# Will this change to a Trainium2 kernel pass its check?

The kernel runs 3 model parts in a row (bertl, olmo1, exaone) on the 8 cores of one Trainium2 chip. It is written with Tile and Bass and kept as a source tree under src/, which a build step joins into one file. The check builds it, runs it in the instruction-level simulator with the race detector on, and compares the outputs with a reference. The source before the change passes.

## The change

~~~diff
--- a/src/common/arena.py
+++ b/src/common/arena.py
@@ -127,6 +127,8 @@
     "gate3": (78336, [128, 4, 16], F32),
     "one_row": (67712, [1, 128], F32),
 }
+def share(k, a, b):
+    return k.span[a][0] < k.span[b][1] and k.span[b][0] < k.span[a][1]
 def place(k):
     nc = k.nc
     base = (nc.sbuf_base + 31) // 32 * 32
@@ -139,5 +141,6 @@
             for n in shape[1:]:
                 size *= n
             assert start + at + size <= end, name
+            k.span[name] = (start + at, start + at + size)
             k.t[name] = nc.alloc_sbuf_tensor_at(name, shape, dtype, offset=base + start + at)
 
--- a/src/common/kit.py
+++ b/src/common/kit.py
@@ -9,7 +9,7 @@
         self.tc, self.nc, self.ins, self.outs = tc, tc.nc, ins, outs
         self.pe, self.act, self.dve = tc.nc.tensor, tc.nc.scalar, tc.nc.vector
         self.pool, self.sp = tc.nc.gpsimd, tc.nc.sync
-        self.t, self.dram, self.named = {}, {}, {}
+        self.t, self.span, self.dram, self.named = {}, {}, {}, {}
     def sem(self, name):
         if name not in self.named:
             self.named[name] = self.tc.alloc_semaphore(name, fresh=name.startswith("r_"))
--- a/src/exaone/ffn.py
+++ b/src/exaone/ffn.py
@@ -1,5 +1,5 @@
 from src.common.banks import work
-from src.common.kit import ACT, ALU
+from src.common.kit import ACT, ALU, EXP_LN
 from src.common.stream import fetched, rows_view, slot
 from src.exaone import plan
 from src.order import base
@@ -20,6 +20,7 @@
     ps = k.bank[b][:, :128].rearrange("p (z i b) -> p z i b", z=2, i=4)
     k.act.wait_ge(k.ready[b], r + 1)
     k.act.activation(k.t["gate3"][:], ps[:, 0], ACT.Silu).then_inc(k.sem("e_gate"))
+    k.act.preload_act_table_set(EXP_LN)
     k.dve.wait_ge(k.sem("e_gate"), 1)
     k.dve.tensor_tensor(k.t["hid3"][:], k.t["gate3"][:], ps[:, 1], ALU.mult).then_inc(k.free[b])
 
--- a/src/exaone/project_out.py
+++ b/src/exaone/project_out.py
@@ -1,7 +1,7 @@
 from src.common.banks import emptied, filled, work
 from src.common.norms import rsqrt
 from src.common.exchange import ARRIVED, gather
-from src.common.kit import ACT, ALU, X, over_tiles, over_tokens
+from src.common.kit import ACT, ALU, EXP_LN, X, over_tiles, over_tokens
 from src.common.stream import fetched, rows_view, slot
 from src.exaone import plan
 from src.exaone.config import EPS, GA
@@ -57,6 +57,7 @@
     k.dve.tensor_tensor(t3[:], t3[:], over_tokens(k.t["e_vec"][:, gain : gain + 16], 16), ALU.mult).then_inc(k.sem("e_t3"))
     k.dve.wait_ge(k.sem("e_t3"), nth + 1)
 def sum_attention(k):
+    k.act.preload_act_table_set(EXP_LN)
     summed(k, "x31", k.t["o3e"], "r_e_o", 0)
 def sum_ffn(k):
     summed(k, "fin", k.t["d3e"], "r_e_d", 1)
--- a/src/exaone/query.py
+++ b/src/exaone/query.py
@@ -1,7 +1,7 @@
 from src.common.banks import emptied, filled, work
 from src.common.exchange import ARRIVED, gather
 from src.common.norms import rsqrt
-from src.common.kit import ACT, ALU, over_tiles
+from src.common.kit import ACT, ALU, EXP_LN, over_tiles
 from src.common.stream import fetched, rows_view, slot
 from src.exaone import plan
 from src.exaone.config import EPS
@@ -47,6 +47,7 @@
     k.pe.wait_ge(k.sem("e_sq"), 1)
     k.pe.wait_ge(k.free[b], r)
     k.pe.matmul(k.bank[b][:, :48], k.t["mean64"][:], k.t["qf_sq"][:], start=True, stop=True).then_inc(k.ready[b])
+    k.act.preload_act_table_set(EXP_LN)
     rsqrt(k, k.bank[b][:, :48], root[:, 0], root[:, 1], k.t["eps"][:, EPS : EPS + 1], (k.ready[b], r + 1), k.free[b], (k.free[b], r + 1), k.sem("e_root"))
     k.dve.wait_ge(k.sem("e_root"), 1)
     k.dve.tensor_tensor(qf, qf, root[:, 1], ALU.mult).then_inc(k.sem("e_qf"))
--- a/src/exaone/softmax.py
+++ b/src/exaone/softmax.py
@@ -1,5 +1,5 @@
 from src.common.banks import emptied, filled, half_words, hold, turn, work
-from src.common.kit import ACT, ALU, X
+from src.common.kit import ACT, ALU, EXP_LN, X
 from src.exaone.config import SCALE
 from src.order import base
 MAX, BIAS, SUM0, SUM1, NEW, TOTAL, INV = range(7)
@@ -25,6 +25,7 @@
     k.dve.wait_ge(k.sem("e_soft"), 1)
     k.dve.wait_ge(k.ready[new], rn + 1)
     k.dve.tensor_scalar(col(k, BIAS), col(k, MAX), k.bank[new][:64, :1], -SCALE, ALU.max, ALU.mult).then_inc(k.sem("e_soft"))
+    k.act.preload_act_table_set(EXP_LN)
     k.act.wait_ge(k.sem("e_soft"), 2)
     for z in range(2):
         b, r = hold(u + z)
--- a/src/order.py
+++ b/src/order.py
@@ -16,8 +16,8 @@
 D = [[("down", t, n) for n in range(4)] for t in range(4)]
 LAST = [(z, 0, i) for i in range(8) for z in ("gate", "up")] + D[0] + D[1] + [("red", 0), ("hand_over",), *G[0], ("rows", 0), *G[1]]
 LAST += [("project",), G[2][0], ("head_norm",), G[2][1], ("rotate",), G[3][0], ("score",), G[3][1], ("red", 1), G[4][0], ("weights",), G[4][1], ("mix3",)]
-LAST += [*G[5], ("rows", 1), ("mixed",), ("o3",), *G[6], *G[7], D[2][0], ("x31",), D[2][1], ("x31_norm",), D[2][2], ("gu3",), D[2][3], ("d3",), *D[3][:3]]
-LAST += [("red", 2), D[3][3], ("rows", 2), ("fin",), ("fin_norm",), ("red", 3), ("rows", 3), ("fin_rows",)]
+LAST += [*G[5], ("rows", 1), ("mixed",), ("o3",), *G[6], *G[7], D[2][0], ("x31",), D[2][1], ("x31_norm",), D[2][2], ("gu3",), D[2][3], ("d3",), *D[3]]
+LAST += [("red", 2), ("rows", 2), ("fin",), ("fin_norm",), ("red", 3), ("rows", 3), ("fin_rows",)]
 ORDER = MIDDLE + LAST
 USES = {"scores": (1, 0, 0), "weigh": (0, 0, 0), "turned": (0, 1, 0), "mix": (0, 0, 1), "op": (1, 0, 0), "sum": (1, 0, 0), "mean": (0, 0, 1), "scale": (0, 0, 1)}
 USES |= {"keys": (0, 1, 0), "gate": (1, 0, 0), "up": (0, 0, 0), "down": (1, 0, 0), "red": (1, 0, 0), "rows": (0, 2, 0), "hand_over": (0, 0, 0)}
--- a/src/schedule.py
+++ b/src/schedule.py
@@ -45,12 +45,7 @@
     banks.place(k)
     pid = k.sp.partition_id()
     k.dram["y0"] = nc.dram_tensor("y0_rows_dram", [768, 1024], BF)
-    rows = [k.t[f"rows{t}"] for t in range(4)]
-    done = {(k.sem("r_y0"), AT_RANK0): [k.dram["y0"][:, :]], (k.sem("y0_own"), 16): [k.dram["y0"][:, :]], (k.sem("y2_done"), 1): [k.t["y2_rows"][:]]}
-    for t in range(4):
-        done[k.sem(f"r_y1_{t}"), AT_RANK0] = [rows[t][:]]
-    rest = [t[:] for n, t in k.t.items() if n != "y2_rows"]
-    with tc.tile_critical(name="layers", done=done | {(k.sem("end"), 1): rest + [k.psum[:]]}):
+    with tc.tile_critical(name="layers", done=finished(k)):
         body(k, pid)
     for arm in tc.SwitchCoreId([mybir.EngineType.SP], n=128):
         if arm.logical % CORES == 0:
@@ -58,7 +53,14 @@
             for t in range(4):
                 if t == 3:
                     nc.sync.dma_start(out=outs[2][:, :], in_=k.t["y2_rows"][:])
-                nc.sync.dma_start(out=outs[1][t * 128 : t * 128 + 128, :], in_=rows[t][:])
+                nc.sync.dma_start(out=outs[1][t * 128 : t * 128 + 128, :], in_=k.t[f"rows{t}"][:])
+def finished(k):
+    ends = {f"rows{t}": (k.sem(f"r_y1_{t}"), AT_RANK0) for t in range(4)} | {"y2_rows": (k.sem("y2_done"), 1)}
+    done = {(k.sem("r_y0"), AT_RANK0): [k.dram["y0"][:, :]], (k.sem("y0_own"), 16): [k.dram["y0"][:, :]], (k.sem("end"), 1): [k.psum[:]]}
+    for name, tensor in k.t.items():
+        end = ends.get(name) or next((ends[n] for n in ends if arena.share(k, n, name)), (k.sem("end"), 1))
+        done.setdefault(end, []).append(tensor[:])
+    return done
 def body(k, pid):
     constants.fetch(k)
     constants.fetch_rows(k, k.act, k.t["b_raw"], [b_tensors(k)[n] for n in B_VECTORS], "b_vec_in")
@@ -77,8 +79,8 @@
     b_loads.fetch_block_rows(k, pid)
     stream.issue(k, loads, 0, 2)
     b_loads.fetch_own_rows(k, pid)
-    stream.issue(k, loads, 2, 10)
-    for arrival, first, last in (("r_b_mix", 10, 21), ("r_o_n", 21, 26), ("r_o_h1", 26, len(loads))):
+    stream.issue(k, loads, 2, 8)
+    for arrival, first, last in (("r_b_mix", 8, 21), ("r_o_n", 21, 26), ("r_o_h1", 26, len(loads))):
         k.sp.wait_ge(k.sem(arrival), ARRIVED)
         stream.issue(k, loads, first, last)
 def bertl(k):
~~~

## Review

The diff replaces the done map in src/schedule.py with finished(k), moves two stream loads behind the r_b_mix wait, and moves ("red", 2) behind the last down step in src/order.py. This look starts from the src/schedule.py hunks: which calls stand in body, before and after the loads?

~~~text
$ cat -n src/schedule.py | sed -n '28,107p'
28	from src.olmo1 import down as o_down
29	from src.olmo1 import fold as o_fold
30	from src.olmo1 import gate_up as o_gate_up
31	from src.olmo1 import handoff as o_handoff
32	from src.olmo1 import loads as o_loads
33	from src.olmo1 import norm_m as o_norm_m
34	from src.olmo1 import oproj as o_oproj
35	from src.olmo1 import plan as o_plan
36	from src.olmo1 import qkv as o_qkv
37	from src.olmo1 import reduce as o_reduce
38	from src.olmo1 import trig as o_trig
39	from src.olmo1.config import tensors as o_tensors
40	from src.order import ORDER
41	def run(tc, ins, outs):
42	    k = Kit(tc, ins, outs)
43	    nc = tc.nc
44	    arena.place(k)
45	    banks.place(k)
46	    pid = k.sp.partition_id()
47	    k.dram["y0"] = nc.dram_tensor("y0_rows_dram", [768, 1024], BF)
48	    rows = [k.t[f"rows{t}"] for t in range(4)]
49	    done = {(k.sem("r_y0"), AT_RANK0): [k.dram["y0"][:, :]], (k.sem("y0_own"), 16): [k.dram["y0"][:, :]], (k.sem("y2_done"), 1): [k.t["y2_rows"][:]]}
50	    for t in range(4):
51	        done[k.sem(f"r_y1_{t}"), AT_RANK0] = [rows[t][:]]
52	    rest = [t[:] for n, t in k.t.items() if n != "y2_rows"]
53	    with tc.tile_critical(name="layers", done=done | {(k.sem("end"), 1): rest + [k.psum[:]]}):
54	        body(k, pid)
55	    for arm in tc.SwitchCoreId([mybir.EngineType.SP], n=128):
56	        if arm.logical % CORES == 0:
57	            nc.sync.dma_start(out=outs[0][:, :], in_=k.dram["y0"][:, :])
58	            for t in range(4):
59	                if t == 3:
60	                    nc.sync.dma_start(out=outs[2][:, :], in_=k.t["y2_rows"][:])
61	                nc.sync.dma_start(out=outs[1][t * 128 : t * 128 + 128, :], in_=rows[t][:])
62	def body(k, pid):
63	    constants.fetch(k)
64	    constants.fetch_rows(k, k.act, k.t["b_raw"], [b_tensors(k)[n] for n in B_VECTORS], "b_vec_in")
65	    k.pool.wait_ge(k.sem("full1"), 32)
66	    constants.fetch_rows(k, k.pool, k.t["o_raw"], [o_tensors(k)[n] for n in ("g_a", "g_m")], "o_vec_in")
67	    o_loads.fetch_small(k)
68	    e_loads.fetch_small(k)
69	    loads = b_loads.weight_loads(k) + o_loads.weight_loads(k, e_loads.keys(k)) + e_loads.weight_loads(k)
70	    stream_loads(k, loads, pid)
71	    bertl(k)
72	    olmo1(k)
73	    for step in ORDER:
74	        STEPS[step[0]](k, *step[1:])
75	    end(k)
76	def stream_loads(k, loads, pid):
77	    b_loads.fetch_block_rows(k, pid)
78	    stream.issue(k, loads, 0, 2)
79	    b_loads.fetch_own_rows(k, pid)
80	    stream.issue(k, loads, 2, 10)
81	    for arrival, first, last in (("r_b_mix", 10, 21), ("r_o_n", 21, 26), ("r_o_h1", 26, len(loads))):
82	        k.sp.wait_ge(k.sem(arrival), ARRIVED)
83	        stream.issue(k, loads, first, last)
84	def bertl(k):
85	    constants.make(k)
86	    b_turn_x.block_positions(k)
87	    b_qkv.project_qk(k)
88	    constants.to_columns(k, k.t["b_raw"], k.t["b_vec"], VEC_ROWS, "b_vec_in", 160, b_plan.T_VEC)
89	    b_qkv.project_v(k)
90	    b_qkv.copy_out(k)
91	    b_turn_x.own_positions(k)
92	    b_attention.run(k)
93	    b_oproj.exchange(k)
94	    constants.to_columns(k, k.t["o_raw"], k.t["o_vec"], 32, "o_vec_in", 32, o_plan.T_VEC)
95	    o_trig.run(k)
96	    e_setup.run(k)
97	    b_oproj.run(k)
98	    b_norm_a.run(k)
99	    o_fold.diagonals(k)
100	    for who in (OWN, PEER):
101	        b_ffn.up(k, who)
102	    for who in (PEER, OWN):
103	        b_ffn.down(k, who)
104	    for j in range(4, 8):
105	        e_keys.early(k, j)
106	    b_norm_m.run(k)
107	def olmo1(k):
~~~

Lines 62-75 show that body calls the constant and small fetches, then stream_loads, then the compute steps; by lines 80-83 and the diff, the two loads that move behind the r_b_mix wait on k.sp are 8 and 9. finished(k) ends tiles sharing bytes with rows0-3 or y2_rows at r_y1_t or y2_done. Which tiles do src/common/arena.py offsets put on those bytes?

~~~text
$ cat -n src/common/arena.py | sed -n '1,80p'
1	from src.common.kit import BF, F32
2	SLOTS, SLOT = 15, 8192
3	CONST, RING = 0, 11264
4	WORK = RING + SLOTS * SLOT
5	END = WORK + 78592
6	SIZE = {BF: 2, F32: 4}
7	CONSTANTS = {
8	    "tab": (0, [128, 612], BF),
9	    "ones_f": (1248, [128, 128], F32),
10	    "ones_h": (1760, [128, 2, 128], BF),
11	    "eps": (2272, [128, 2], F32),
12	    "b_vec": (2304, [128, 70], F32),
13	    "b_raw": (2656, [70, 128], BF),
14	    "scaled_bq": (2912, [128, 2], F32),
15	    "y0": (3072, [128, 8, 96], BF),
16	    "y0_rows": (4608, [96, 1024], BF),
17	    "trig": (6656, [128, 2, 512], BF),
18	    "o_vec": (8704, [128, 32], F32),
19	    "e_vec": (8832, [128, 32], F32),
20	    "e_gain": (8960, [128, 2], F32),
21	    "turn": (8992, [128, 3, 128], F32),
22	    "mean64": (10528, [128, 128], F32),
23	    "hid3": (11040, [128, 4, 16], BF),
24	    "one_col": (11168, [128, 1], F32),
25	}
26	BERTL = {
27	    "tab_f": (0, [128, 612], F32),
28	    "xb": (2560, [128, 3, 1024], BF),
29	    "xo": (8704, [96, 1024], BF),
30	    "xt": (10752, [128, 8, 384], BF),
31	    "xot": (16896, [128, 8, 96], BF),
32	    "q": (18432, [128, 2, 384], BF),
33	    "k": (19968, [128, 2, 384], BF),
34	    "v": (21504, [128, 3, 256], BF),
35	    "p": (23040, [128, 4, 384], BF),
36	    "pt0": (26112, [128, 2, 3, 384], BF),
37	    "pt1": (53248, [128, 2, 3, 384], BF),
38	    "stat": (30720, [128, 3, 12], F32),
39	    "mix": (30880, [128, 8, 2, 3, 16], BF),
40	    "mixr": (32416, [128, 8, 96], BF),
41	    "x1": (33952, [128, 8, 96], F32),
42	    "sq": (37024, [128, 8, 96], BF),
43	    "rstd": (38560, [128, 2, 96], F32),
44	    "h1": (39328, [128, 8, 96], BF),
45	    "x1n": (40864, [128, 8, 96], F32),
46	    "hid": (43936, [128, 2, 16, 96], BF),
47	    "h1_peer": (10752, [128, 8, 96], BF),
48	    "y_peer": (12288, [128, 8, 96], BF),
49	    "y_part": (68608, [128, 8, 96], BF),
50	    "y": (50080, [128, 8, 96], F32),
51	}
52	OLMO1 = {
53	    "nt": (0, [128, 8, 8, 64], BF),
54	    "nord": (8192, [128, 8, 512], BF),
55	    "ab": (16384, [128, 2, 2, 512], BF),
56	    "diag_g": (18432, [128, 16, 128], BF),
57	    "q2": (20480, [128, 2, 512], BF),
58	    "k2": (22528, [128, 2, 512], BF),
59	    "v2": (24576, [128, 4, 256], BF),
60	    "p2": (26624, [128, 4, 512], BF),
61	    "pt2": (30720, [128, 2, 1280], BF),
62	    "n0": (53248, [128, 8, 64], F32),
63	    "n0_sq": (55296, [128, 8, 64], BF),
64	    "nb": (56320, [128, 8, 64], BF),
65	    "root2": (50176, [128, 2, 64], F32),
66	    "o_raw": (57856, [32, 128], BF),
67	    "trig_raw": (58112, [128, 2, 4, 2, 64], BF),
68	    "fsum": (60416, [128, 2, 96], F32),
69	    "stat2": (50688, [128, 3, 8], F32),
70	    "part_o0": (16384, [128, 2048], BF),
71	    "part_o1": (8192, [128, 2048], BF),
72	    "recv_o0": (39936, [128, 2048], BF),
73	    "recv_o1": (44032, [128, 2048], BF),
74	    "recv_o2": (61440, [128, 2048], BF),
75	    "recv_o3": (65536, [128, 2048], BF),
76	    "ht": (0, [128, 2, 8, 16, 32], BF),
77	    "hid2": (16384, [128, 8, 256], BF),
78	    "gate": (20480, [128, 2, 256], F32),
79	    "recv": (22528, [128, 2, 2048], BF),
80	    "part": (30720, [128, 2048], BF),
~~~

Lines 7-80 list constants, BERTL's tiles and the first part of OLMO1's, all placed at fixed offsets, with no rows0-3 or y2_rows among them. This look continues src/common/arena.py into its second half: where do rows0-3 and y2_rows lie, and which tiles of the last layer lie on the same bytes, so that finished(k) would end them early?

~~~text
$ cat -n src/common/arena.py | sed -n '80,143p'
80	    "part": (30720, [128, 2048], BF),
81	    "x2": (35840, [128, 16, 64], F32),
82	    "c2": (53248, [128, 2, 16, 32], F32),
83	    "sq2": (57344, [128, 2, 16, 32], BF),
84	    "hb": (59392, [128, 2, 16, 32], BF),
85	    "mix2": (48128, [128, 2, 512], BF),
86	    "y1t": (51200, [128, 4, 16, 16], BF),
87	    "rows0": (53248, [128, 2048], BF),
88	    "rows1": (57344, [128, 2048], BF),
89	    "rows2": (0, [128, 2048], BF),
90	    "rows3": (4096, [128, 2048], BF),
91	    "kt": (61440, [128, 8, 1024], BF),
92	    "ones_g": (77824, [128, 128], F32),
93	}
94	EXAONE = {
95	    "dup": (61440, [128, 2, 3, 128], F32),
96	    "cs_raw": (64512, [1, 2, 32], BF),
97	    "cs": (64640, [1, 2, 128], F32),
98	    "e_raw": (65664, [32, 128], BF),
99	    "gain_raw": (65920, [2, 2, 64], BF),
100	    "turn_sin": (66176, [128, 3, 128], F32),
101	    "x3e": (39936, [128, 8, 256], BF),
102	    "o3e": (44032, [128, 8, 256], BF),
103	    "qf": (48128, [128, 3, 16], F32),
104	    "qf_sq": (48320, [128, 48], F32),
105	    "root3": (48512, [128, 2, 48], F32),
106	    "qr": (48896, [128, 5, 16], BF),
107	    "qp": (49056, [128, 8, 4, 16], BF),
108	    "stat3": (50688, [64, 8], F32),
109	    "prod": (50816, [64, 4, 16], F32),
110	    "vn": (51072, [16, 64], BF),
111	    "d3e": (61440, [128, 8, 256], BF),
112	    "p3": (65536, [64, 1024], BF),
113	    "pt3": (67584, [128, 8, 64], BF),
114	    "diag": (68608, [64, 16, 64], F32),
115	    "mix3": (72704, [64, 64], F32),
116	    "mix3e": (72960, [64, 4, 64], BF),
117	    "mt3": (73472, [128, 2, 16], BF),
118	    "sq3": (73536, [128, 16, 16], F32),
119	    "part3": (74560, [128, 16], F32),
120	    "t3": (74624, [128, 16, 16], F32),
121	    "x31": (75648, [128, 16, 16], F32),
122	    "x31b": (76672, [128, 16, 16], BF),
123	    "o3m": (77184, [128, 256], BF),
124	    "d3m": (65536, [128, 256], BF),
125	    "y2": (66048, [128, 16, 16], BF),
126	    "y2_rows": (68608, [16, 2048], BF),
127	    "gate3": (78336, [128, 4, 16], F32),
128	    "one_row": (67712, [1, 128], F32),
129	}
130	def place(k):
131	    nc = k.nc
132	    base = (nc.sbuf_base + 31) // 32 * 32
133	    slab = nc.alloc_sbuf_tensor("slab", [128, END // 4], F32)
134	    areas = [(CONST, RING, CONSTANTS), (WORK, END, BERTL), (WORK, END, OLMO1), (WORK, END, EXAONE)]
135	    areas.append((RING, WORK, {f"slot{i}": (i * SLOT, [128, SLOT // 2], BF) for i in range(SLOTS)}))
136	    for start, end, plan in areas:
137	        for name, (at, shape, dtype) in plan.items():
138	            size = SIZE[dtype]
139	            for n in shape[1:]:
140	                size *= n
141	            assert start + at + size <= end, name
142	            k.t[name] = nc.alloc_sbuf_tensor_at(name, shape, dtype, offset=base + start + at)
~~~

Offsets put rows2 and rows3 at 0-8192, rows0 and rows1 at 53248-61440 and y2_rows at 68608-72704; EXAONE tiles miss the rows bytes, but diag and kt meet y2_rows. Which steps, named by ORDER in src/order.py, write and hand over rows0-3 and signal r_y1 and end, in the rest of src/schedule.py?

~~~text
$ cat -n src/schedule.py | sed -n '107,175p'
107	def olmo1(k):
108	    o_handoff.run(k)
109	    b_rows.run(k)
110	    o_fold.run(k)
111	    o_qkv.run(k)
112	    b_rows.send(k)
113	STEPS = {"scores": o_attention.scores, "weigh": o_attention.weigh, "turned": o_attention.turned, "mix": o_attention.mix, "op": o_oproj.run}
114	STEPS |= {"sum": o_oproj.add_up, "mean": o_norm_m.mean, "scale": o_norm_m.scale, "keys": e_keys.run}
115	STEPS |= {"gate": o_gate_up.gate, "up": o_gate_up.up, "down": o_down.run, "red": o_reduce.run, "rows": o_reduce.rows}
116	STEPS |= {"hand_over": e_query.hand_over, "project": e_query.project, "head_norm": e_query.head_norm, "rotate": e_query.rotate}
117	STEPS |= {"score": e_softmax.score, "weights": e_softmax.weights, "mix3": e_values.mix, "mixed": e_values.mixed}
118	STEPS |= {"o3": e_out.attention_part, "x31": e_out.sum_attention, "x31_norm": e_out.after_attention, "gu3": e_ffn.run}
119	STEPS |= {"d3": e_out.ffn_part, "fin": e_out.sum_ffn, "fin_norm": e_final.run, "fin_rows": e_final.rows}
120	def end(k):
121	    k.pool.wait_ge(k.sem("sent"), SENT + 16 * 3)
122	    k.pool.wait_ge(k.sem("credits_out"), 32)
123	    for t in range(4):
124	        k.pool.wait_ge(k.sem(f"o_mid_sent{t}"), 16)
125	        k.pool.wait_ge(k.sem(f"o_sent{t}"), 16)
126	    k.pool.wait_ge(k.sem("pair_sent"), 32)
127	    rows_sent(k, 5)
128	    k.pool.sem_inc(k.sem("end"), 1)
~~~

Lines 115 and 120-128 answer in part: red and rows are o_reduce.run and o_reduce.rows, and k.pool raises end after the sent waits and rows_sent(k, 5). STEPS leads to src/olmo1/reduce.py: which engine writes rows t, with what increments of r_y1_t, and what depends on the place of red 2 and of the last down step?

~~~text
$ cat -n src/olmo1/reduce.py | sed -n '1,75p'
1	from src.common.banks import emptied, filled, half_words, turn, work
2	from src.common.exchange import ARRIVED, give_credit, to_rank0
3	from src.common.kit import ALU
4	from src.order import base
5	def run(k, t):
6	    b, r = work(base("red", t))
7	    k.pe.wait_ge(k.sem(f"r_o_part{t}"), ARRIVED)
8	    k.pe.wait_ge(k.free[b], r)
9	    for m in range(16):
10	        mm = k.pe.matmul(k.bank[b][:, m * 16 : m * 16 + 16], k.t["recv"][:, t % 2, m * 128 : m * 128 + 128], k.tab["sum16"], start=True, stop=True)
11	    mm.then_inc(k.ready[b])
12	    k.dve.wait_ge(k.ready[b], r + 1)
13	    ps = k.bank[b][:, :256].rearrange("p (m c) -> p m c", m=16)
14	    k.dve.tensor_tensor(k.t["y1t"][:, t], ps, k.t["x2"][:, :, t * 16 : t * 16 + 16], ALU.add).then_inc(k.free[b])
15	    if t < 2:
16	        k.pool.wait_ge(*filled(k, work, base("red", t)))
17	        give_credit(k, f"r_o_credit{t}")
18	def rows(k, t):
19	    k.pe.wait_ge(*emptied(k, work, base("red", t)))
20	    dst = k.t[f"rows{t}"][:16, :]
21	    for z in range(2):
22	        u = base("rows", t, ring=1) + z
23	        b, r = turn(u)
24	        k.pe.wait_ge(k.free[b], r)
25	        for m in range(8):
26	            last = k.pe.transpose(half_words(k, b)[:16, m * 128 : m * 128 + 128], k.t["y1t"][:, t, 8 * z + m, :], k.tab["ident"])
27	        last.then_inc(k.ready[b])
28	        engine = (k.act, k.dve)[z]
29	        engine.wait_ge(*filled(k, turn, u))
30	        out, src = dst[:, z * 1024 : z * 1024 + 1024], half_words(k, b)[:16, :]
31	        copy = k.act.copy(out, src) if z == 0 else k.dve.tensor_copy(out, src)
32	        copy.then_inc(k.free[b])
33	        k.pool.wait_ge(*emptied(k, turn, u))
34	    to_rank0(k, lambda rank: k.t[f"rows{t}"][16 * rank : 16 * rank + 16, :], dst, f"r_y1_{t}")
~~~

Lines 18-34 show that act and dve copy into rows{t}[:16], pool waits for both banks to be emptied and then calls to_rank0 with r_y1_{t}; what depends on red 2's place is not settled. The import on line 2 leads to src/common/exchange.py: what does AT_RANK0 count, does rank 0's own copy raise r_y1_{t}, and what does rows_sent wait for?

~~~text
$ cat -n src/common/exchange.py | sed -n '1,60p'
1	from concourse.replica_groups import get_cc_xor_peer_info
2	from src.common.kit import CORES, GROUPS
3	ARRIVED = 16
4	CREDIT = 16
5	SENT = 16 * 4
6	def route(logical):
7	    rank = logical % CORES
8	    return get_cc_xor_peer_info(logical, rank) if rank else None
9	AT_RANK0 = sum(route(r).peer_dma_mask.bit_count() for r in range(1, CORES))
10	def to_rank0(k, place, src, arrival):
11	    for arm in k.pool.switch_core_id(n=128):
12	        peer = route(arm.logical)
13	        if peer:
14	            k.pool.remote_dma(place(arm.logical % CORES), src, remote_sem=k.sem(arrival), local_sem=k.sem("rows_sent"), pid=peer.peer_pid,
15	                              routing_id=peer.peer_routing_id, dma_engine_mask=peer.peer_dma_mask)
16	            k.pool.sem_inc(k.sem(arrival), AT_RANK0)
17	PAIR = 16
18	def to_peer(k, out, src, arrival):
19	    for arm in k.pool.switch_core_id(n=128):
20	        peer = get_cc_xor_peer_info(arm.logical, 1)
21	        assert peer.peer_dma_mask.bit_count() == PAIR
22	        k.pool.remote_dma(out, src, remote_sem=k.sem(arrival), local_sem=k.sem("pair_sent"), pid=peer.peer_pid, routing_id=peer.peer_routing_id,
23	                          dma_engine_mask=peer.peer_dma_mask)
24	def rows_sent(k, sends):
25	    for arm in k.pool.switch_core_id(n=128):
26	        peer = route(arm.logical)
27	        if peer:
28	            k.pool.wait_ge(k.sem("rows_sent"), sends * peer.peer_dma_mask.bit_count())
29	def scatter(k, out, src, arrival, pattern, first=False, sent="sent"):
30	    return k.pool.remote_dma_broadcast_einops(out, src, remote_sem=k.sem(arrival), local_sem=k.sem(sent), rearrange=pattern,
31	                                              bir_kernel_barrier=GROUPS if first else None)
32	def gather(k, out, src, arrival, pattern, sent="sent"):
33	    return k.pool.remote_dma_broadcast_einops(out, src, remote_sem=k.sem(arrival), local_sem=k.sem(sent), repeat=pattern)
34	def give_credit(k, credit):
35	    return k.pool.remote_sem_update_broadcast(k.sem(credit), k.sem("credits_out"), replica_group_size=8)
~~~

Lines 9-16 show that AT_RANK0 sums the DMA mask bits of ranks 1-7 and that rank 0, with no peer, raises nothing, so on rank 0 nothing in to_rank0 tells r_y1_t that its own act and dve copies into rows{t}[:16] are done; rows_sent waits only for local sends. Where does the library apply the done map of tile_critical named in the diff, and does a tensor named under two keys wait for both?

~~~text
$ grep -rnE 'tile_critical|\bdone\b' lib/concourse
(library or docs, not printed)
~~~

The grep pointed to lib/concourse/tile_rust.pyi line 849 for tile_critical and line 854 for its done argument, without the rule itself. This look reads from there: what does a done entry promise about the listed memory, is the wait of a later reader limited to the named semaphore, and what of a tensor listed under several keys?

~~~text
$ cat -n lib/concourse/tile_rust.pyi | sed -n '846,925p'
(library or docs, not printed)
~~~

Those lines gave only the signature, a map from a semaphore and count to a list of accesses; the rule for later readers and for double listing was not shown. The docs folder may state it: what do its lines on done= say a reader after the critical block waits for, and of memory listed more than once?

~~~text
$ grep -rnE 'done=|done\[|`done`|done map' docs
(library or docs, not printed)
~~~

The grep showed, in docs/trainium-docs/programming-models/02-tile.md line 147, that being listed under more than one key makes a tile count as finished only at the point where every one of those keys has been reached, so the old rows tiles waited for r_y1 and end, the new for r_y1 alone. This reads lines 135-165: does overlap with other placed tensors, or the exit drain, still make the SP DMA wait for the local copies?

~~~text
$ cat -n docs/trainium-docs/programming-models/02-tile.md | sed -n '135,165p'
(library or docs, not printed)
~~~

Lines 147 and 153 have code after the body that depends on what it did with a listed tile wait for that tile's values; so likely just r_y1 values hold the rows DMAs. Still open: an SP wait in the body that orders rank 0's copies, y2_done's place, and loads 8 and 9 behind r_b_mix. Where do k.sp instructions, y2_done, weight_loads and fetched appear in src?

~~~text
$ grep -rnE 'k\.sp\b|y2_done|weight_loads\(|fetched\(k' src
src/olmo1/down.py:13:            fetched(k, k.pe, plan.N_DOWN + kk // 2)
src/olmo1/fold.py:14:        fetched(k, k.pe, plan.N_QKV + z)
src/olmo1/loads.py:6:def weight_loads(k, keys):
src/olmo1/gate_up.py:16:    fetched(k, k.pe, n)
src/olmo1/oproj.py:10:        fetched(k, k.pe, plan.N_O)
src/bertl/ffn.py:12:        fetched(k, k.pe, plan.N_UP + q)
src/bertl/ffn.py:44:            fetched(k, k.pe, plan.N_DOWN + q)
src/bertl/loads.py:6:def weight_loads(k):
src/bertl/loads.py:24:        k.sp.dma_start(out=k.t["xb"][:, t, :], in_=x[bass.ds((pid // 4) * 384 + t * 128, 128), :]).then_inc(k.sem(f"b_x_in{t}"), 16)
src/bertl/loads.py:28:        k.sp.dma_start(out=k.t["xo"][t * 16 : t * 16 + 16, :], in_=x[bass.ds(pid * 16 + t * 128, 16), :]).then_inc(k.sem("b_own_in"), 16)
src/bertl/qkv.py:15:    fetched(k, k.pe, plan.N_QK)
src/bertl/qkv.py:25:    fetched(k, k.pe, plan.N_V)
src/bertl/oproj.py:16:        fetched(k, k.pe, plan.N_O + i)
src/schedule.py:46:    pid = k.sp.partition_id()
src/schedule.py:49:    done = {(k.sem("r_y0"), AT_RANK0): [k.dram["y0"][:, :]], (k.sem("y0_own"), 16): [k.dram["y0"][:, :]], (k.sem("y2_done"), 1): [k.t["y2_rows"][:]]}
src/schedule.py:69:    loads = b_loads.weight_loads(k) + o_loads.weight_loads(k, e_loads.keys(k)) + e_loads.weight_loads(k)
src/schedule.py:82:        k.sp.wait_ge(k.sem(arrival), ARRIVED)
src/common/stream.py:7:def fetched(k, engine, n):
src/common/stream.py:18:            k.sp.wait_ge(*loads[n - SLOTS].release)
src/common/stream.py:20:            k.sp.dma_start(out=view, in_=src).then_inc(k.sem(f"full{n % SLOTS}"), 16)
src/exaone/query.py:18:    fetched(k, k.pe, plan.N_Q)
src/exaone/query.py:19:    fetched(k, k.pe, plan.N_KV)
src/exaone/final.py:26:    k.pool.sem_inc(k.sem("y2_done"), 1)
src/exaone/values.py:15:        fetched(k, k.pe, plan.N_V + z)
src/exaone/project_out.py:14:        fetched(k, k.pe, n + i)
src/exaone/ffn.py:13:            fetched(k, k.pe, n)
src/exaone/loads.py:19:def weight_loads(k):
src/exaone/keys.py:17:    fetched(k, k.pe, before.N_KEYS + j // 4)
~~~

The grep lists SP waits only at src/schedule.py 82 and src/common/stream.py 18, both for loads, and no fetched in reduce.py or final.py; it puts y2_done at src/exaone/final.py 26, whose order was not shown. Before attention, bertl/qkv.py fetches N_QK and N_V. In src/bertl/loads.py, at which positions do these loads stand, against 8?

~~~text
$ cat -n src/bertl/loads.py | sed -n '1,30p'
1	from concourse import bass
2	from src.bertl import plan
3	from src.bertl.config import tensors
4	from src.common.banks import filled, hold, work
5	from src.common.stream import Load, block, rows_view, slot
6	def weight_loads(k):
7	    w = tensors(k)
8	    qk = slot(k, plan.N_QK)
9	    halves = (qk[:, :2048], qk[:, 2048:])
10	    out = [Load([(rows_view(v, 8, 256), w[n].rearrange("(p m) n -> p m n", p=128)) for v, n in zip(halves, ("w_q", "w_k"))],
11	                filled(k, work, plan.W_QKV + 3))]
12	    v, src = rows_view(slot(k, plan.N_V), 8, 256), w["w_v"].rearrange("(p m) n -> p m n", p=128)
13	    out.append(Load([(v[:64], src[:64]), (v[64:], src[64:])], filled(k, work, plan.W_QKV + 6)))
14	    for i in range(2):
15	        out.append(block(k, plan.N_O + i, w["w_o"][i * 512 : i * 512 + 512, :], 4, 1024, filled(k, work, plan.W_OUT + 7)))
16	    for q in range(4):
17	        out.append(block(k, plan.N_UP + q, w["w_up"][:, q * 512 : q * 512 + 512], 8, 512, filled(k, work, plan.W_UP + 8 + 2 * q + 1)))
18	    for q in range(4):
19	        out.append(block(k, plan.N_DOWN + q, w["w_down"][q * 512 : q * 512 + 512, :], 4, 1024, filled(k, hold, plan.L_DOWN + 1)))
20	    return out
21	def fetch_block_rows(k, pid):
22	    x = tensors(k)["x"]
23	    for t in range(3):
24	        k.sp.dma_start(out=k.t["xb"][:, t, :], in_=x[bass.ds((pid // 4) * 384 + t * 128, 128), :]).then_inc(k.sem(f"b_x_in{t}"), 16)
25	def fetch_own_rows(k, pid):
26	    x = tensors(k)["x"]
27	    for t in range(6):
28	        k.sp.dma_start(out=k.t["xo"][t * 16 : t * 16 + 16, :], in_=x[bass.ds(pid * 16 + t * 128, 16), :]).then_inc(k.sem("b_own_in"), 16)
~~~

The last lines place Q/K and V first, two w_o loads, four w_up loads, then four w_down loads, so positions 8 and 9 are w_down; bertl fetches Q/K and V ahead of the exchange and runs ffn.down later. That makes a deadlock unlikely. Still open: bank turns after red 2 moves, the table preloads, y2_done's order. Does the race on rank 0's rows copies decide the check?

## Verdict

1. The change ends rows0-3 and tiles sharing their bytes at r_y1_t, y2_rows and its sharers at y2_done; it also delays loads 8 and 9, moves red 2 and preloads activation tables.
2. Before, rows0-3 stood under r_y1_t and, through rest, under end. The Tile page says that such a tile is finished when both are reached. k.pool raises end (schedule.py:128) after every rows step; each waited for both copies' banks to be emptied (reduce.py:33).
3. On rank 0, act and dve copy into rows{t}[:16] (reduce.py:28-32). exchange.py:9-16 sums the DMA mask bits of ranks 1-7 in AT_RANK0, and rank 0, without a peer, signals nothing. So r_y1_t shows only the peers' rows.
4. Now the SP output DMA of rows{t}, which reads all 128 rows, waits for r_y1_t alone. SP's waits in the body concern loads (schedule.py:82, stream.py:18). In ORDER no weight-fetching step follows rows 2, so no load wait likely covers those copies. The y2_rows DMA comes after rows2's DMA. Peers' arrival does not prove rank 0's copies: this likely fires.
5. Loads 8 and 9 are w_down (bertl/loads.py:10-19), used after the exchange: deadlock unlikely.
6. EXAONE offsets avoid rows bytes. Open, with less weight: bank turns after red 2 moves, table preloads, y2_done's order.

Forecast: data race.

## The check

~~~text
tile_stack_bertl_olmo1_exaone.py: 47 modules, 1801 lines
E   concourse.bass_interp.WorkerRaceCondition: Worker process crashed during simulation: 1 (exit code 1)
E   Worker 1 raised bass_rust.RaceCondition: Single-core race (core 0)
E   READ(timed_kernel/rows1_170) without proper synchronization with prior op WRITE(timed_kernel/rows1_170) which is Activation instruction #181, but this READ is only synchronized with Activation instructions through #180. The current op is SDMA packets on HWDGE queue of SP (qSPDynamicHW) engines 0,1,2,3,4,5,6,7,8,9,10,11,12,13,14,15 (#93 on engine 0).
E   Prior Instruction I-4774 : ACT TensorCopy wait:S[ready4]>=22 out=[dt.bfloat16@timed_kernel/rows1_170_set:[[2048, 16], [1, 1024]]] in=[dt.bfloat16@psum_set+4096:[[8192, 16], [1, 1024]]]  update:S[free4]++1 layer=timed_kernel
E   Current Instruction I-6744 :  SP DMACopy wait:S[r_y1_1]>=80 out=[dt.bfloat16@out_1_set+262144:[[2048, 128], [1, 2048]]] in=[dt.bfloat16@timed_kernel/rows1_170_set:[[2048, 128], [1, 2048]]] queue=qSPDynamicHW mode=Copy oob_is_err=True cce_op=AluOpType.bypass single_packet=False ant_dge_precooked=True  update:S[DMAHW2_88]+=16 layer=timed_kernel
E   Prior WRITE AP: PhysicalAccessPattern(ap=[[2048, 16], [1, 1024]], offset=0, dtype=dt.bfloat16, dynamic_ap_info=None, memref='timed_kernel/rows1_170', memsetref='timed_kernel/rows1_170_set', shape_register=None, bass_ap=None)
E   Current READ AP: PhysicalAccessPattern(ap=[[2048, 128], [1, 2048]], offset=0, dtype=dt.bfloat16, dynamic_ap_info=None, memref='timed_kernel/rows1_170', memsetref='timed_kernel/rows1_170_set', shape_register=None, bass_ap=None)
E   Shadow view of prior WRITE:2030
E   Shadow view of current READ:2058
E   Prior Instruction Traceback:
E     File "test_sim_stack_bertl_olmo1_exaone.py", line 1161, in test_tile_stack_bertl_olmo1_exaone
E       _rtest()
E     File "test_sim_stack_bertl_olmo1_exaone.py", line 867, in test_tile_stack_bertl_olmo1_exaone
E       _ret = tile_stack_bertl_olmo1_exaone_kernel(tc, ins, outs)
E     File "src/main.py:6, in tile_stack_bertl_olmo1_exaone_kernel
E       schedule__run(tc, ins, outs)
E     File "src/schedule.py:49, in schedule__run
E       schedule__body(k, pid)
E     File "src/schedule.py:76, in schedule__body
E       schedule__STEPS[step[0]](k, *step[1:])
E     File "src/olmo1/reduce.py:31, in olmo1_reduce__rows
E       copy = k.act.copy(out, src) if z == 0 else k.dve.tensor_copy(out, src)
E   Current Instruction Traceback:
E     File "test_sim_stack_bertl_olmo1_exaone.py", line 1161, in test_tile_stack_bertl_olmo1_exaone
E       _rtest()
E     File "test_sim_stack_bertl_olmo1_exaone.py", line 867, in test_tile_stack_bertl_olmo1_exaone
E       _ret = tile_stack_bertl_olmo1_exaone_kernel(tc, ins, outs)
E     File "src/main.py:6, in tile_stack_bertl_olmo1_exaone_kernel
E       schedule__run(tc, ins, outs)
E     File "src/schedule.py:56, in schedule__run
E       nc.sync.dma_start(out=outs[1][t * 128 : t * 128 + 128, :], in_=k.t[f"rows{t}"][:])
E   caused by RuntimeError: in instruction I-6744: OpDebugInfo(OpDebugInfoData { op_name: None, tensorizer_id: None, filename: Some("tile_stack_bertl_olmo1_exaone.py"), lineno: Some(1720), bass_funcname: Some("schedule__run"), kernel_name: Some("test_tile_stack_bertl_olmo1_exaone:timed_kernel"), 
1 failed
~~~

## Finding the cause

The output names rank 0's activation copy into rows1 against SP's output DMA that waits only for r_y1_1 at 80, so the race does decide it. The y2_done order was left open, and src/exaone/final.py line 26 raises that semaphore. Which engine writes y2_rows there, and does pool wait for every write before it raises y2_done, so that this pattern can serve rows0-3?

~~~text
$ cat -n src/exaone/final.py | sed -n '1,30p'
1	from src.common.banks import emptied, half_words, turn
2	from src.common.kit import ALU
3	from src.exaone.config import GM
4	from src.exaone.project_out import normed
5	from src.order import base
6	def run(k):
7	    normed(k, "fin", GM, 1)
8	    k.dve.wait_ge(k.sem("e_x31"), 2)
9	    k.dve.tensor_tensor(k.t["y2"][:], k.t["t3"][:], k.t["x31"][:], ALU.add).then_inc(k.sem("e_y2"))
10	def rows(k):
11	    k.pe.wait_ge(k.sem("e_y2"), 1)
12	    for z in range(2):
13	        u = base("fin_rows", ring=1) + z
14	        b, r = turn(u)
15	        k.pe.wait_ge(k.free[b], r)
16	        for m in range(8):
17	            last = k.pe.transpose(half_words(k, b)[:16, m * 128 : m * 128 + 128], k.t["y2"][:, 8 * z + m, :], k.tab["ident"])
18	        last.then_inc(k.ready[b])
19	        engine = (k.act, k.dve)[z]
20	        engine.wait_ge(k.ready[b], r + 1)
21	        out, src = k.t["y2_rows"][:, z * 1024 : z * 1024 + 1024], half_words(k, b)[:16, :]
22	        copy = k.act.copy(out, src) if z == 0 else k.dve.tensor_copy(out, src)
23	        copy.then_inc(k.free[b])
24	    for z in range(2):
25	        k.pool.wait_ge(*emptied(k, turn, base("fin_rows", ring=1) + z))
26	    k.pool.sem_inc(k.sem("y2_done"), 1)
~~~

One possible cure is a local semaphore raised on each core, and the diff shows Kit.sem in src/common/kit.py allocating by name, fresh for r_ names. What does that code do with a new name without r_, and is any list or limit of semaphores kept in the file?

~~~text
$ cat -n src/common/kit.py | sed -n '1,40p'
1	from concourse import bass, mybir
2	BF, F32 = mybir.dt.bfloat16, mybir.dt.float32
3	ACT, ALU, X = mybir.ActivationFunctionType, mybir.AluOpType, mybir.AxisListType.X
4	GROUPS = [list(range(8))]
5	CORES = 8
6	EXP_LN = "natural_log_exp_and_others"
7	class Kit:
8	    def __init__(self, tc, ins, outs):
9	        self.tc, self.nc, self.ins, self.outs = tc, tc.nc, ins, outs
10	        self.pe, self.act, self.dve = tc.nc.tensor, tc.nc.scalar, tc.nc.vector
11	        self.pool, self.sp = tc.nc.gpsimd, tc.nc.sync
12	        self.t, self.span, self.dram, self.named = {}, {}, {}, {}
13	    def sem(self, name):
14	        if name not in self.named:
15	            self.named[name] = self.tc.alloc_semaphore(name, fresh=name.startswith("r_"))
16	        return self.named[name]
17	def over_tiles(ap, n):
18	    p, f = ap.shape
19	    return ap.unsqueeze(1).to_broadcast([p, n, f])
20	def over_tokens(ap, n):
21	    p, m = ap.shape
22	    return ap.unsqueeze(2).to_broadcast([p, m, n])
~~~

In src/exaone/final.py lines 24-26 pool waits for both emptied banks and then raises y2_done, which settles the y2_rows order; src/common/kit.py lines 13-16 allocate any new name on first use, with no list or limit in the lines read. Does a local count of the same kind, raised after line 33 of reduce.py and listed for rows0-3, remove the race on rows1 while end stays out of their wait?

The message names, on core 0, ACT TensorCopy I-4774 writing rows1 (src/olmo1/reduce.py:31) and SP DMACopy I-6744 reading it (src/schedule.py:56), whose printed wait is r_y1_1>=80. AT_RANK0 sums the DMA mask bits of ranks 1-7 (src/common/exchange.py:9). In to_rank0, rank 0 has no peer and raises nothing (lines 11-16). So the value can be reached while rank 0's own copy into rows1[:16] is unfinished. Pool waits for that copy at reduce.py:33, but signals it to SP nowhere in rows. Formerly rows1 stood also under end, which pool raised after that wait. finished(k) in the change lists each rows tile under r_y1_t alone, and so dropped that order. The map lists rows0, rows2 and rows3 in the same way.

~~~diff
--- a/src/olmo1/reduce.py
+++ b/src/olmo1/reduce.py
@@ -31,5 +31,6 @@
         copy = k.act.copy(out, src) if z == 0 else k.dve.tensor_copy(out, src)
         copy.then_inc(k.free[b])
         k.pool.wait_ge(*emptied(k, turn, u))
+    k.pool.sem_inc(k.sem("y1_own"), 1)
     to_rank0(k, lambda rank: k.t[f"rows{t}"][16 * rank : 16 * rank + 16, :], dst, f"r_y1_{t}")
 
--- a/src/schedule.py
+++ b/src/schedule.py
@@ -60,6 +60,8 @@
     for name, tensor in k.t.items():
         end = ends.get(name) or next((ends[n] for n in ends if arena.share(k, n, name)), (k.sem("end"), 1))
         done.setdefault(end, []).append(tensor[:])
+    for t in range(4):
+        done[k.sem("y1_own"), t + 1] = [k.t[f"rows{t}"][:]]
     return done
 def body(k, pid):
     constants.fetch(k)
~~~

The check likely passes: each rows DMA waits for r_y1_t and for y1_own at t + 1, which pool raises after both local copies, in the order rows 0 to 3. The remaining risk is a second fault in the moved red 2 or the table preloads, hidden so far by this race.

~~~text
tile_stack_bertl_olmo1_exaone.py: 47 modules, 1804 lines
Relative error of output 0 in the simulator: 3.034e-03
Relative error of output 1 in the simulator: 5.762e-03
Relative error of output 2 in the simulator: 8.779e-03
1 passed
~~~

The fix was run again with one part left out at a time (lines of the changed kernel):
- src/olmo1/reduce.py:34: needed; without it: E   concourse.bass_interp.DeadlockException: Deadlock detected!
- src/schedule.py:63: needed; without it: E   concourse.bass_interp.WorkerRaceCondition: Worker process crashed during simulation: 1 (exit code 1)

## Why

In src/olmo1/reduce.py, act and dve copy each core's own rows into rows{t}[:16]. AT_RANK0 (src/common/exchange.py) sums mask bits of ranks 1 to 7; rank 0, without a peer, raises nothing in to_rank0. The changed finished(k) lists rows1 under r_y1_1 alone; the old map also listed it under end, which pool raises after waiting for the copies. The failing run reports a RaceCondition on core 0: SP's DMACopy, waiting for r_y1_1>=80, reads rows1 without being ordered after the activation copy. With y1_own raised by pool and listed for rows0-3, the check passed; without the listing, a race returned. The runs do not isolate the other three tiles.

Rank 0's output read of rows1 raced under the peers' arrival count alone and held when a semaphore raised after rank 0's own copies was listed too.

Read before the verdict: src/schedule.py:28-107, src/common/arena.py:1-80, src/common/arena.py:80-143, src/schedule.py:107-175, src/olmo1/reduce.py:1-75, src/common/exchange.py:1-60, lib/concourse/tile_rust.pyi:846-925, docs/trainium-docs/programming-models/02-tile.md:135-165, src/bertl/loads.py:1-30.
